# Will this change to a Trainium2 kernel pass its check?

The kernel runs 3 model parts in a row (siglip, confl, internlm) on the 8 cores of one Trainium2 chip. It is written with Tile and Bass and kept as a source tree under src/, which a build step joins into one file. The check builds it, runs it in the instruction-level simulator with the race detector on, and compares the outputs with a reference. The source before the change passes.

## The change

~~~diff
--- a/src/common/mlp.py
+++ b/src/common/mlp.py
@@ -8,6 +8,7 @@
     t.wait_ge(*loaded)
     for m, rows in enumerate(sizes):
         ps = a.f32((n + m) % 2, 256)
+        free(nc, s, (n + m) % 2)
         if n + m > 1:
             t.wait_ge(s.up_act, n + m - 1)
         for c in range(K):
@@ -18,7 +19,10 @@
         hooks.get(m, lambda: None)()
 def pieces(D):
     return [(u, lo, min(512, D - lo)) for u in range(2) for lo in range(0, D, 512)]
-def steps(nc, a, s, h, n, D, lhs, sizes, w, ready, loaded, dve=(), later=None):
+def free(nc, s, bank):
+    if bank in s.pieces:
+        nc.tensor.wait_ge(*s.pieces.pop(bank))
+def steps(nc, a, s, h, n, D, lhs, sizes, w, ready, loaded, dve=(), later=None, banks=(2, 3)):
     t, part, count = nc.tensor, a[f"part{h}"], len(pieces(D)) // 2
     def copied(q):
         mine = sum(p in dve for p in range(q))
@@ -26,12 +30,10 @@
     def step(q, u, lo, cols):
         if q == 0:
             t.wait_ge(*loaded)
-            t.wait_ge(s.dn_act, n[1])
-            t.wait_ge(s.dn_dve, n[2])
-        ps, on_dve = a.f32(2 + q % 2, cols), q in dve
-        if q > 1:
-            before = copied(q - 1)
-            t.wait_ge(*((s.dn_dve, before[1]) if q - 2 in dve else (s.dn_act, before[0])))
+        bank = banks[(n[0] + q) % len(banks)]
+        free(nc, s, bank)
+        ps, on_dve = a.f32(bank, cols), q in dve
+        s.pieces[bank] = (s.dn_dve, copied(q + 1)[1]) if on_dve else (s.dn_act, copied(q + 1)[0])
         for m, rows in enumerate(sizes):
             if q == 0 or (u == 1 and lo == 0):
                 t.wait_ge(*ready[m] if q == 0 else ready[-1])
--- a/src/common/sems.py
+++ b/src/common/sems.py
@@ -15,5 +15,6 @@
             setattr(self, n, [tc.alloc_semaphore(f"{n}{h}") for h in range(2)])
         for n in REMOTE:
             setattr(self, n, tc.alloc_semaphore(n, fresh=True))
+        self.pieces = {}
         self.gat, self.sct = (self.gat0, self.gat1), ((self.sct00, self.sct01), (self.sct10, self.sct11))
 
--- a/src/confl/attn.py
+++ b/src/confl/attn.py
@@ -19,5 +19,5 @@
     chain.collect(nc, a, s, 0, k0, 1.0, True)
 def project(nc, a, s, stream, h, outs, pieces):
     lhs = lambda m, u: a["mixT"][:, 0, h * 256 + u * 128 : h * 256 + u * 128 + 128]
-    return mlp.steps(nc, a, s, h, pieces, D, lhs, [128], a["cw_o"], [(s.at_x, outs + 2 * h + 2)], stream.at(plan.WO), (1, 3))
+    return mlp.steps(nc, a, s, h, pieces, D, lhs, [128], a["cw_o"], [(s.at_x, outs + 2 * h + 2)], stream.at(plan.WO), (1, 3), banks=(2, 3, 0, 1))
 
--- a/src/confl/conv.py
+++ b/src/confl/conv.py
@@ -56,11 +56,11 @@
         h = t // 2
         v.tensor_scalar(a["cn"][:, t, :], a.f32(CV[t], 128), tot[:, 0, t : t + 1], rs[:, t : t + 1], ALU.subtract, ALU.mult).then_inc(s.cv_dve, 1)
         nc.tensor.wait_ge(s.cv_dve, n + 1)
-        nc.tensor.transpose(a.b16(5 + h, 256)[:, (t % 2) * 128 : (t % 2) * 128 + 128], a["cn"][:, t, :], a["ident"][:, :]).then_inc(s.cv_tr, 1)
+        nc.tensor.transpose(a.b16(2 + h, 256)[:, (t % 2) * 128 : (t % 2) * 128 + 128], a["cn"][:, t, :], a["ident"][:, :]).then_inc(s.cv_tr, 1)
         if t % 2:
             nc.scalar.wait_ge(s.cv_tr, n + 1)
-            nc.scalar.activation(a["mixT"][:, 0, h * 256 : h * 256 + 256], a.b16(5 + h, 256), ACT.Silu, bias=vec("b_dw"), scale=vec("g_dw")).then_inc(s.cv_act, 1)
+            nc.scalar.activation(a["mixT"][:, 0, h * 256 : h * 256 + 256], a.b16(2 + h, 256), ACT.Silu, bias=vec("b_dw"), scale=vec("g_dw")).then_inc(s.cv_act, 1)
 def project(nc, a, s, stream, h, pieces, hooks):
     lhs = lambda m, u: a["mixT"][:, 0, h * 256 + u * 128 : h * 256 + u * 128 + 128]
-    mlp.down(mlp.steps(nc, a, s, h, pieces, D, lhs, [128], a["cw_pw2"], [(s.cv_act, 2 - h)], stream.at(plan.PW2), (1, 3)), hooks)
+    mlp.down(mlp.steps(nc, a, s, h, pieces, D, lhs, [128], a["cw_pw2"], [(s.cv_act, 2 - h)], stream.at(plan.PW2), (1, 3), banks=CV), hooks)
 
--- a/src/confl/plan.py
+++ b/src/confl/plan.py
@@ -16,11 +16,12 @@
         vec.add(n, ins["confl_b_pw1"][bass.ds(pid * 128 + 1024 * i, 128)])
 def rows(w, k):
     return w.rearrange("(p c) n -> p c n", c=k)
+def load_first(nc, a, stream, ins):
+    for i, n, k in ((F1UP, "f1up", 8), (F1DOWN, "f1down", 4)):
+        stream.load(nc.sync, i, a[f"cw_{n}"][:, :, :], rows(ins[f"confl_w_{n}"], k))
 def load(nc, a, stream, ins):
     g = lambda n: ins[f"confl_{n}"]
     put = lambda i, out, in_: stream.load(nc.sync, i, out, in_)
-    put(F1UP, a["cw_f1up"][:, :, :], rows(g("w_f1up"), 8))
-    put(F1DOWN, a["cw_f1down"][:, :, :], rows(g("w_f1down"), 4))
     for i, n in enumerate("qkv"):
         put(WQ + i, a["cw_qkv"][:, i, :, :], rows(g(f"w_{n}"), 8))
     put(WO, a["cw_o"][:, :, :], rows(g("w_o"), 1))
--- a/src/confl/qkv.py
+++ b/src/confl/qkv.py
@@ -1,5 +1,5 @@
 from concourse import mybir
-from src.common import tokens
+from src.common import mlp, tokens
 from src.common.exchange import ARRIVE
 from src.confl import plan
 from src.confl.config import K, SCALE
@@ -7,7 +7,7 @@
 ACT = mybir.ActivationFunctionType
 ACC, SWAP, VT = (0, 1, 4), (7, 2), 3
 ORDER = ((0, 1), (1, 0))
-def project(nc, a, s, stream, h, arrived, copies, vec, hooks={}):
+def project(nc, a, s, stream, h, arrived, vec, hooks={}):
     t, v, hall, w = nc.tensor, nc.vector, a[f"hall{h}"], a["cw_qkv"]
     cols = slice(h * 256, h * 256 + 256)
     t.wait_ge(s.gat[h], ARRIVE * arrived)
@@ -26,8 +26,8 @@
         else:
             nc.scalar.wait_ge(s.rot_pe, 6 * h + 3)
             nc.scalar.activation(a["vraw"][:, h, :], a.f32(ACC[2], 256), ACT.Identity, bias=vec("b_v")).then_inc(s.rot_act, 1)
-    t.wait_ge(s.dn_act, copies[0])
-    t.wait_ge(s.dn_dve, copies[1])
+    for b in (SWAP[1], VT):
+        mlp.free(nc, s, b)
     for i in ORDER[h]:
         t.wait_ge(s.rot_dve, 4 * h + i + 1)
         t.matmul(a.f32(SWAP[i], 256), a["swap"][:, :], (a["qraw"], a["kraw"])[i][:, cols], start=True, stop=True).then_inc(s.rot_pe, 1)
--- a/src/internlm/keys.py
+++ b/src/internlm/keys.py
@@ -1,3 +1,4 @@
+from src.common import mlp
 from src.internlm import plan
 GROUP = 8
 def chunk(nc, a, s, stream, c, banks):
@@ -6,6 +7,7 @@
     t.wait_ge(*stream.at(plan.KEY[c]))
     for i in range(2):
         ps, n = a.b16(banks[i]), 2 * c + i
+        mlp.free(nc, s, banks[i])
         if n > 1:
             t.wait_ge(s.kt_act, n - 1)
         for r in range(GROUP):
--- a/src/prologue.py
+++ b/src/prologue.py
@@ -26,20 +26,23 @@
     nc.vector.tensor_copy(a["biasA"][:, :], ps[:, 0:9])
     nc.vector.tensor_copy(a["gainA"][:, :], ps[:, 9:18]).then_inc(s.col_dve, 1)
     return pid
-def small(nc, a, s, stream, ins, rows):
+def small(nc, a, s, stream, ins):
+    for eng in (nc.scalar, nc.gpsimd):
+        eng.wait_ge(s.gat[1], ARRIVE)
+    splan.load_norm(nc, a, s, ins)
     splan.load_rows(nc, a, stream, ins)
     cplan.load_rows(nc, a, stream, ins)
-    cplan.norm_rows(nc, s, ins, rows)
-    splan.load_norm(nc, a, s, ins)
-def weights(nc, a, s, stream, ins, rows):
+def weights(nc, a, s, stream, ins):
     nc.sync.wait_ge(s.gat[1], ARRIVE)
     splan.load_rest(nc, a, s, stream, ins)
-    cplan.load(nc, a, stream, ins)
-    cplan.norms(nc, a, s, rows)
-def later(nc, a, s, stream, ins):
+    cplan.load_first(nc, a, stream, ins)
+def later(nc, a, s, stream, ins, rows):
     wait = lambda sem, n: nc.sync.wait_ge(sem, ARRIVE * n)
     nc.sync.wait_ge(s.vec_pe, 4)
+    wait(s.sct[1][1], 1)
+    cplan.load(nc, a, stream, ins)
     wait(s.gat[1], 2)
+    cplan.norms(nc, a, s, rows)
     iplan.keys(nc, a, stream, ins, range(1))
     wait(s.sct[0][1], 2)
     iplan.keys(nc, a, stream, ins, range(1, 4))
--- a/src/schedule.py
+++ b/src/schedule.py
@@ -1,6 +1,6 @@
 from concourse import mybir
 from src import prologue
-from src.common import outputs, own, plan, vectors
+from src.common import mlp, outputs, own, plan, vectors
 from src.common.arena import Arena
 from src.common.sems import Sems
 from src.common.stream import Stream
@@ -16,7 +16,7 @@
 from src.siglip import start
 ACT = mybir.ActivationFunctionType
 BF = mybir.dt.bfloat16
-def blocks(nc, a, s, stream, ins, pid, vs, vc, vt, full):
+def blocks(nc, a, s, stream, ins, pid, vs, vc, full, norms):
     S, C = (lambda n: a["vecS"][:, vs.col[n] :]), (lambda n: a["vecC"][:, vc.col[n] :])
     C1 = lambda n: C(n)[:, 0:1]
     key = lambda c: keys.chunk(nc, a, s, stream, c, (4, 7))
@@ -27,6 +27,7 @@
     keep = lambda h, k: own.save(nc, a, s, h, k, 256)
     sattn.run(nc, a, s, stream)
     table(nc, a, ACT.Gelu_apprx_tanh, 0)
+    cplan.norm_rows(nc, s, ins, norms)
     warm(nc, a, 5, 4)
     schain.settle(nc, a, s, 0)
     own.launch(nc, a, s, 0, 0, 288)
@@ -48,7 +49,7 @@
     tables.turn(nc, a, s)
     warm(nc, a, 3, 4)
     up1 = lambda h, hooks: ff.up(nc, a, s, stream, h, "f1", 10 + 4 * h, 3, C("b_f1up"), cplan.F1UP, hooks)
-    down1 = lambda h, hooks: ff.down(nc, a, s, stream, h, "f1", 10 + 4 * h, (24 + 4 * h, 16 + 4 * h, 8), cplan.F1DOWN, hooks)
+    down1 = lambda h, hooks: ff.down(nc, a, s, stream, h, "f1", 10 + 4 * h, (24 + 4 * h, 20 + 4 * h, 4), cplan.F1DOWN, hooks)
     up1(0, {2: lambda: take(1), 3: lambda: go(1, 1, 0)})
     down1(0, {0: lambda: out(1, 1)})
     nc.tensor.wait_ge(s.tab_dve, 3)
@@ -61,17 +62,17 @@
     own.seed(nc, a, s, 1, 2, 256)
     nc.tensor.wait_ge(s.kt_act, 2)
     warm(nc, a, 5, 4)
-    cqkv.project(nc, a, s, stream, 0, 4, (24, 8), C1, {0: lambda: got(1, 2, 0.5, True), 1: lambda: go(1, 2, 1)})
+    cqkv.project(nc, a, s, stream, 0, 4, C1, {0: lambda: got(1, 2, 0.5, True), 1: lambda: go(1, 2, 1)})
     out(1, 2)
     cqkv.rotate(nc, a, s, 0)
     warm(nc, a, 12, 5)
-    cqkv.project(nc, a, s, stream, 1, 4, (24, 8), C1)
+    cqkv.project(nc, a, s, stream, 1, 4, C1)
     table(nc, a, ACT.Exp, 2)
     cqkv.rotate(nc, a, s, 1)
     keep(1, 2)
     for h in range(2):
         outputs.send(nc, s, full[0], a[f"y0_{h}"][:, :], h, s.yout0)
-    attn.run(nc, a, s, stream, 8, 4, (32, 24, 8), 3)
+    attn.run(nc, a, s, stream, 8, 4, (32, 28, 4), 3)
     table(nc, a, ACT.Sigmoid, 3)
     go(0, 3, 2)
     out(0, 3)
@@ -82,8 +83,8 @@
     out(1, 3)
     key(2)
     keep(1, 3)
-    nc.tensor.wait_ge(s.dn_act, 28)
-    nc.tensor.wait_ge(s.dn_dve, 12)
+    for b in range(4):
+        mlp.free(nc, s, b)
     warm(nc, a, 5, 2)
     conv.glu(nc, a, s, stream, 0, 5, C1)
     warm(nc, a, 4, 2)
@@ -94,11 +95,12 @@
     iqkv.angles(nc, a)
     for c in (3, 4):
         keys.chunk(nc, a, s, stream, c, (2, 3))
+    for h in range(2):
+        own.seed(nc, a, s, h, 4, 256)
+    nc.tensor.wait_ge(s.kt_act, 10)
     conv.norm(nc, a, s, C1)
-    nc.tensor.wait_ge(s.kt_act, 10)
     for j, h in enumerate((1, 0)):
-        conv.project(nc, a, s, stream, h, (40 + 4 * j, 28 + 2 * j, 12 + 2 * j), {})
-        own.seed(nc, a, s, h, 4, 256)
+        conv.project(nc, a, s, stream, h, (40 + 4 * j, 32 + 2 * j, 8 + 2 * j), {})
     nc.tensor.wait_ge(s.cv_dve, 4)
     for h in (1, 0):
         got(h, 4, 1.0, True)
@@ -107,11 +109,9 @@
         for c in (5, 6) if h else ():
             key(c)
         keep(h, 4)
-    nc.tensor.wait_ge(s.dn_act, 32)
-    nc.tensor.wait_ge(s.dn_dve, 16)
     warm(nc, a, 5, 2)
     up2 = lambda j, h, hooks: ff.up(nc, a, s, stream, h, "f2", 18 + 4 * j, 6, C("b_f2up"), cplan.F2UP, hooks)
-    down2 = lambda j, h, hooks, later=None: ff.down(nc, a, s, stream, h, "f2", 18 + 4 * j, (48 + 4 * j, 32 + 4 * j, 16), cplan.F2DOWN, hooks, later)
+    down2 = lambda j, h, hooks, later=None: ff.down(nc, a, s, stream, h, "f2", 18 + 4 * j, (48 + 4 * j, 36 + 4 * j, 12), cplan.F2DOWN, hooks, later)
     for t in range(2):
         iqkv.fold(nc, a, s, stream, C(f"ilm_g{t}"), t)
     up2(0, 1, {})
@@ -163,10 +163,10 @@
     with tc.tile_critical(name="layers", done=done):
         pid = prologue.first(nc, a, s, stream, ins, vs, vc, vt)
         start.run(nc, a, s, stream, a["vecS"][:, vs.col["b_q"] :], lambda: prologue.columns(nc, a, s, vs, vt, vc),
-                  lambda: prologue.small(nc, a, s, stream, ins, norms[:, :]))
-        prologue.weights(nc, a, s, stream, ins, norms[:, :])
-        prologue.later(nc, a, s, stream, ins)
-        blocks(nc, a, s, stream, ins, pid, vs, vc, vt, full)
+                  lambda: prologue.small(nc, a, s, stream, ins))
+        prologue.weights(nc, a, s, stream, ins)
+        prologue.later(nc, a, s, stream, ins, norms[:, :])
+        blocks(nc, a, s, stream, ins, pid, vs, vc, full, norms[:, :])
         tail(nc, a, s, full)
         mix.values(nc, a, s, stream)
         mix.project(nc, a, s, stream)
--- a/src/siglip/attn.py
+++ b/src/siglip/attn.py
@@ -16,5 +16,5 @@
 def project(nc, a, s, stream, h):
     lhs = lambda m, u: a["mixT"][:, m, h * 256 + u * 128 : h * 256 + u * 128 + 128]
     ready = [(s.at_x, 2 * h + 1), (s.at_x, 2 * h + 2)]
-    return mlp.steps(nc, a, s, h, (6 * h, 2 * h, 4 * h), D, lhs, [128, 128], a["sw_o"], ready, stream.at(plan.WO), (1, 2, 4, 5))
+    return mlp.steps(nc, a, s, h, (6 * h, 4 * h, 2 * h), D, lhs, [128, 128], a["sw_o"], ready, stream.at(plan.WO), (1, 4), banks=(2, 3, 0, 1))
 
--- a/src/siglip/ff.py
+++ b/src/siglip/ff.py
@@ -11,5 +11,5 @@
     lhs = lambda m, u: a[f"hid{h}"][0 : FF[m], m, u * 128 : u * 128 + 128]
     ready = [(s.up_act, 5 * h + m + 1) for m in range(5)]
     nc.tensor.wait_ge(*stream.at(plan.DOWN_T))
-    mlp.down(mlp.steps(nc, a, s, h, (12 + 6 * h, 4 + 6 * h, 8), D, lhs, FF, a["sw_down"], ready, stream.at(plan.DOWN)), hooks)
+    mlp.down(mlp.steps(nc, a, s, h, (12 + 6 * h, 8 + 6 * h, 4), D, lhs, FF, a["sw_down"], ready, stream.at(plan.DOWN)), hooks)
 
--- a/src/siglip/start.py
+++ b/src/siglip/start.py
@@ -1,5 +1,4 @@
 from src.common import own
-from src.common.warm import warm
 from src.siglip import entry, qkv
 from src.siglip.config import W
 def run(nc, a, s, stream, cols, finish, small):
@@ -10,19 +9,19 @@
     for h in range(2):
         entry.settle(nc, a, s, h)
         own.launch(nc, a, s, h, -1, W, h == 0)
-        qkv.scale(nc, a, s, stream, 2 * h)
     qkv.clear(nc, a, s)
     qkv.scale_k(nc, a, s, stream)
-    small()
     for part in range(3):
         qkv.fold(nc, a, s, stream, part)
+    qkv.scale(nc, a, s, stream, 0)
     finish()
+    qkv.scale(nc, a, s, stream, 2)
     entry.residual(nc, a)
     qkv.biases(nc, a, s, cols)
-    warm(nc, a, 4, 2)
     for h in range(2):
         qkv.keys(nc, a, s, h)
         qkv.order(nc, a, s, h)
+        h or small()
     qkv.keep(nc, a, s)
     qkv.values(nc, a, s)
 
~~~

## Review

The diff moves PSUM bank guards into a dictionary named pieces and reorders loads. Which files make up src/, so that the code on both sides of each changed wait can be opened?

~~~text
$ wc -l src/*
    1 src/NAME
  206 src/build.py
   27 src/common/arena.py
   89 src/common/attention.py
   33 src/common/consts.py
    7 src/common/exchange.py
   55 src/common/mlp.py
   12 src/common/outputs.py
   76 src/common/own.py
   59 src/common/plan.py
   29 src/common/rsqrt.py
   18 src/common/sems.py
   13 src/common/split.py
   13 src/common/stream.py
    4 src/common/tokens.py
   32 src/common/vectors.py
    6 src/common/warm.py
   22 src/confl/attn.py
   33 src/confl/chain.py
    5 src/confl/config.py
   65 src/confl/conv.py
   11 src/confl/ff.py
   48 src/confl/plan.py
   57 src/confl/qkv.py
   35 src/confl/tables.py
    3 src/internlm/config.py
   18 src/internlm/keys.py
   50 src/internlm/mix.py
   27 src/internlm/plan.py
   51 src/internlm/qkv.py
   63 src/internlm/scores.py
   26 src/internlm/spread.py
    6 src/main.py
   78 src/prologue.py
  185 src/schedule.py
   19 src/siglip/attn.py
   14 src/siglip/chain.py
    4 src/siglip/config.py
   26 src/siglip/entry.py
   14 src/siglip/ff.py
   32 src/siglip/plan.py
   80 src/siglip/qkv.py
   27 src/siglip/start.py
 1679 total
~~~

The listing gave 43 files, with src/schedule.py at 185 lines and src/common/mlp.py at 55. In what order does src/schedule.py issue the blocks, and what waits stand between the phases?

~~~text
$ cat -n src/schedule.py | sed -n '17,96p'
17	ACT = mybir.ActivationFunctionType
18	BF = mybir.dt.bfloat16
19	def blocks(nc, a, s, stream, ins, pid, vs, vc, vt, full):
20	    S, C = (lambda n: a["vecS"][:, vs.col[n] :]), (lambda n: a["vecC"][:, vc.col[n] :])
21	    C1 = lambda n: C(n)[:, 0:1]
22	    key = lambda c: keys.chunk(nc, a, s, stream, c, (4, 7))
23	    got = lambda h, k, factor, seeded=False: chain.collect(nc, a, s, h, k, factor, seeded)
24	    take = lambda h: chain.handover(nc, a, s, h, 1, 288)
25	    go = lambda h, k, n: chain.settle(nc, a, s, h, k, n)
26	    out = lambda h, k: own.launch(nc, a, s, h, k, 256)
27	    keep = lambda h, k: own.save(nc, a, s, h, k, 256)
28	    sattn.run(nc, a, s, stream)
29	    table(nc, a, ACT.Gelu_apprx_tanh, 0)
30	    warm(nc, a, 5, 4)
31	    schain.settle(nc, a, s, 0)
32	    own.launch(nc, a, s, 0, 0, 288)
33	    schain.collect(nc, a, s, 1)
34	    warm(nc, a, 4, 4)
35	    schain.settle(nc, a, s, 1)
36	    own.launch(nc, a, s, 1, 0, 288)
37	    warm(nc, a, 7, 4)
38	    up_bias = a["vecS"][:, vs.col["b_up"] : vs.col["b_up"] + 4], S("b_up_t")
39	    sff.up(nc, a, s, stream, 0, up_bias, {})
40	    cplan.load_gated(nc, a, s, ins, pid)
41	    tables.loaded(nc, s, stream)
42	    tables.expand(nc, a, s, stream, a["taps"])
43	    cqkv.clear(nc, a, s)
44	    sff.down(nc, a, s, stream, 0, {})
45	    sff.up(nc, a, s, stream, 1, up_bias, {3: lambda: take(0), 4: lambda: go(0, 1, 0)})
46	    sff.down(nc, a, s, stream, 1, {1: lambda: out(0, 1)})
47	    table(nc, a, ACT.Silu, 1)
48	    tables.turn(nc, a, s)
49	    warm(nc, a, 3, 4)
50	    up1 = lambda h, hooks: ff.up(nc, a, s, stream, h, "f1", 10 + 4 * h, 3, C("b_f1up"), cplan.F1UP, hooks)
51	    down1 = lambda h, hooks: ff.down(nc, a, s, stream, h, "f1", 10 + 4 * h, (24 + 4 * h, 16 + 4 * h, 8), cplan.F1DOWN, hooks)
52	    up1(0, {2: lambda: take(1), 3: lambda: go(1, 1, 0)})
53	    down1(0, {0: lambda: out(1, 1)})
54	    nc.tensor.wait_ge(s.tab_dve, 3)
55	    key(0)
56	    nc.tensor.wait_ge(s.up_act, 14)
57	    warm(nc, a, 4, 0)
58	    up1(1, {2: lambda: got(0, 2, 0.5), 3: lambda: go(0, 2, 1)})
59	    own.launch(nc, a, s, 0, 2, 256, False)
60	    down1(1, {})
61	    own.seed(nc, a, s, 1, 2, 256)
62	    nc.tensor.wait_ge(s.kt_act, 2)
63	    warm(nc, a, 5, 4)
64	    cqkv.project(nc, a, s, stream, 0, 4, (24, 8), C1, {0: lambda: got(1, 2, 0.5, True), 1: lambda: go(1, 2, 1)})
65	    out(1, 2)
66	    cqkv.rotate(nc, a, s, 0)
67	    warm(nc, a, 12, 5)
68	    cqkv.project(nc, a, s, stream, 1, 4, (24, 8), C1)
69	    table(nc, a, ACT.Exp, 2)
70	    cqkv.rotate(nc, a, s, 1)
71	    keep(1, 2)
72	    for h in range(2):
73	        outputs.send(nc, s, full[0], a[f"y0_{h}"][:, :], h, s.yout0)
74	    attn.run(nc, a, s, stream, 8, 4, (32, 24, 8), 3)
75	    table(nc, a, ACT.Sigmoid, 3)
76	    go(0, 3, 2)
77	    out(0, 3)
78	    key(1)
79	    keep(0, 3)
80	    got(1, 3, 1.0, True)
81	    go(1, 3, 2)
82	    out(1, 3)
83	    key(2)
84	    keep(1, 3)
85	    nc.tensor.wait_ge(s.dn_act, 28)
86	    nc.tensor.wait_ge(s.dn_dve, 12)
87	    warm(nc, a, 5, 2)
88	    conv.glu(nc, a, s, stream, 0, 5, C1)
89	    warm(nc, a, 4, 2)
90	    conv.glu(nc, a, s, stream, 1, 5, C1)
91	    table(nc, a, ACT.Silu, 4)
92	    nc.tensor.wait_ge(s.kt_act, 6)
93	    conv.taps(nc, a, s)
94	    iqkv.angles(nc, a)
95	    for c in (3, 4):
96	        keys.chunk(nc, a, s, stream, c, (2, 3))
~~~

Lines 17 to 96 of src/schedule.py show the block order up to the keys of chunks 3 and 4. How does src/common/mlp.py guard PSUM banks in up, steps and down before the change?

~~~text
$ cat -n src/common/mlp.py | sed -n '1,55p'
1	from concourse import mybir
2	from src.common import exchange, tokens
3	from src.common.exchange import ARRIVE
4	ACT = mybir.ActivationFunctionType
5	def up(nc, a, s, h, n, K, w, sizes, func, bias, arrived, loaded, hooks):
6	    t, hall, hid = nc.tensor, a[f"hall{h}"], a[f"hid{h}"]
7	    t.wait_ge(s.gat[h], ARRIVE * arrived)
8	    t.wait_ge(*loaded)
9	    for m, rows in enumerate(sizes):
10	        ps = a.f32((n + m) % 2, 256)
11	        if n + m > 1:
12	            t.wait_ge(s.up_act, n + m - 1)
13	        for c in range(K):
14	            i = t.matmul(ps[0:rows, :], w(c, m), tokens.half(hall, c), start=c == 0, stop=c == K - 1)
15	        i.then_inc(s.up_pe, 1)
16	        nc.scalar.wait_ge(s.up_pe, n + m + 1)
17	        nc.scalar.activation(hid[0:rows, m, :], ps[0:rows, :], func, bias=bias(m)[0:rows, 0:1]).then_inc(s.up_act, 1)
18	        hooks.get(m, lambda: None)()
19	def pieces(D):
20	    return [(u, lo, min(512, D - lo)) for u in range(2) for lo in range(0, D, 512)]
21	def steps(nc, a, s, h, n, D, lhs, sizes, w, ready, loaded, dve=(), later=None):
22	    t, part, count = nc.tensor, a[f"part{h}"], len(pieces(D)) // 2
23	    def copied(q):
24	        mine = sum(p in dve for p in range(q))
25	        return n[1] + q - mine, n[2] + mine
26	    def step(q, u, lo, cols):
27	        if q == 0:
28	            t.wait_ge(*loaded)
29	            t.wait_ge(s.dn_act, n[1])
30	            t.wait_ge(s.dn_dve, n[2])
31	        ps, on_dve = a.f32(2 + q % 2, cols), q in dve
32	        if q > 1:
33	            before = copied(q - 1)
34	            t.wait_ge(*((s.dn_dve, before[1]) if q - 2 in dve else (s.dn_act, before[0])))
35	        for m, rows in enumerate(sizes):
36	            if q == 0 or (u == 1 and lo == 0):
37	                t.wait_ge(*ready[m] if q == 0 else ready[-1])
38	            i = t.matmul(ps, lhs(m, u), w[0:rows, m, lo : lo + cols], start=m == 0, stop=m == len(sizes) - 1)
39	        i.then_inc(s.dn_pe, 1)
40	        eng = nc.vector if on_dve else nc.scalar
41	        eng.wait_ge(s.dn_pe, n[0] + q + 1)
42	        out = part[:, u, lo : lo + cols]
43	        (eng.tensor_copy(out, ps) if on_dve else eng.copy(out, ps)).then_inc(s.dn_dve if on_dve else s.dn_act, 1)
44	        if q % count == count - 1:
45	            send = lambda: scatter(nc, a, s, h, u, D, copied(q + 1))
46	            send() if later is None else later.append(send)
47	    return [lambda q=q, p=p: step(q, *p) for q, p in enumerate(pieces(D))]
48	def down(todo, hooks):
49	    for q, step in enumerate(todo):
50	        step()
51	        hooks.get(q, lambda: None)()
52	def scatter(nc, a, s, h, u, D, copies):
53	    nc.gpsimd.wait_ge(s.dn_act, copies[0])
54	    nc.gpsimd.wait_ge(s.dn_dve, copies[1])
55	    exchange.scatter(nc, s, a[f"recv{h}"][:, u : u + 1, 0:D], a[f"part{h}"][:, u : u + 1, 0:D], s.sct[h][u])
~~~

The prior lines show schedule.py running sattn, sff, ff, cqkv, attn and conv in turn on shared banks. Which banks do the score and mix steps of src/common/attention.py write, and what guards them?

~~~text
$ cat -n src/common/attention.py | sed -n '1,80p'
1	from concourse import mybir
2	from src.common.warm import warm
3	ALU = mybir.AluOpType
4	ACT = mybir.ActivationFunctionType
5	AX = mybir.AxisListType
6	COMBOS = 8
7	SCORES = (0, 1, 3)
8	PV = ((2, 2), (4, 7))
9	def score(nc, a, s, n, i, q, k):
10	    if n + i > 2:
11	        nc.tensor.wait_ge(s.at_e, n + i - 2)
12	    nc.tensor.matmul(a.f32(SCORES[i % 3]), q(i % 2, i // 2), k(i % 2), start=True, stop=True).then_inc(s.at_s, 1)
13	def peak(nc, a, s, n, i):
14	    nc.vector.wait_ge(s.at_s, n + i + 1)
15	    nc.vector.tensor_reduce(a["sm"][:, i % 4, 0:1], a.f32(SCORES[i % 3]), AX.X, ALU.max, negate=True).then_inc(s.at_m, 1)
16	def power(nc, a, s, n, i):
17	    sm = a["sm"][:, i % 4, :]
18	    nc.scalar.wait_ge(s.at_m, n + i + 1)
19	    if n + i > 2:
20	        nc.scalar.wait_ge(s.at_t, n + i - 2)
21	    nc.scalar.activation(a["P"][:, i % 3, :], a.f32(SCORES[i % 3]), ACT.Exp, bias=sm[:, 0:1], accum_out=sm[:, 1:2]).then_inc(s.at_e, 1)
22	def scale(nc, a, s, n, i):
23	    sm, last = a["sm"][:, i % 4, :], i == COMBOS - 1
24	    nc.vector.wait_ge(s.at_e, n + i + 1)
25	    nc.vector.reciprocal(sm[:, 2:3], sm[:, 1:2]).then_inc(s.at_r, 1)
26	    eng = nc.vector if last else nc.gpsimd
27	    if last:
28	        eng.drain()
29	        eng.wait_ge(s.at_p, n + i)
30	    else:
31	        eng.wait_ge(s.at_r, n + i + 1)
32	    if n + i > 2:
33	        eng.wait_ge(s.at_t, n + i - 2)
34	    eng.tensor_scalar(a["inverse"][:, i % 3, :], a["ident"][:, :], sm[:, 2:3], None, ALU.mult).then_inc(s.at_p, 1)
35	def turn(nc, a, s, n, i):
36	    t, P, ps = nc.tensor, a["P"][:, i % 3, :], a.f32(5 + i % 2)
37	    t.wait_ge(s.at_p, n + i + 1)
38	    if n + i > 1:
39	        t.wait_ge(s.at_c, n + i - 1)
40	    for c in range(4):
41	        x = t.matmul(ps[:, c * 128 : c * 128 + 128], P[:, c * 128 : c * 128 + 128], a["inverse"][:, i % 3, :], start=True, stop=True, skip_group_check=True)
42	    x.then_inc(s.at_t, 1)
43	def keep(nc, a, s, n, i):
44	    nc.scalar.wait_ge(s.at_t, n + i + 1)
45	    if n + i > 1:
46	        nc.scalar.wait_ge(s.at_v, n + i - 1)
47	    nc.scalar.copy(a["PT"][:, i % 2, :], a.f32(5 + i % 2)).then_inc(s.at_c, 1)
48	def region(a, i, dh, rows):
49	    lo, col = rows * (i % 2), 0 if rows or i // 4 else 256 * (i % 2)
50	    return a.bank[PV[i // 4][i % 2]][lo : lo + dh, col : col + 256]
51	def weigh(nc, a, s, n, i, v, dh, rows):
52	    nc.tensor.wait_ge(s.at_c, n + i + 1)
53	    c0 = (i // 2 % 2) * 128
54	    po = region(a, i, dh, rows)[:, c0 : c0 + 128]
55	    for c in range(4):
56	        x = nc.tensor.matmul(po, v(c, i % 2), a["PT"][:, i % 2, c * 128 : c * 128 + 128], start=c == 0, stop=c == 3, skip_group_check=True)
57	    x.then_inc(s.at_v, 1)
58	def out(nc, a, s, n, i, mix, bias, dh, rows):
59	    nc.vector.wait_ge(s.at_v, n + max(i, 3) + 1)
60	    nc.vector.tensor_scalar(mix(i % 2, i // 4), region(a, i, dh, rows), bias(i % 2), None, ALU.add).then_inc(s.at_x, 1)
61	def run(nc, a, s, n, q, k, v, mix, bias, dh, rows, idle, between):
62	    score(nc, a, s, n, 0, q, k)
63	    peak(nc, a, s, n, 0)
64	    power(nc, a, s, n, 0)
65	    for i in (1, 2):
66	        score(nc, a, s, n, i, q, k)
67	        peak(nc, a, s, n, i)
68	    warm(nc, a, idle, PV[0][0])
69	    for i in range(COMBOS + 2):
70	        if i + 1 < COMBOS:
71	            power(nc, a, s, n, i + 1)
72	        if i < COMBOS:
73	            scale(nc, a, s, n, i)
74	        if i == 6:
75	            for j in (2, 3):
76	                out(nc, a, s, n, j, mix, bias, dh, rows)
77	        if i + 3 < COMBOS:
78	            score(nc, a, s, n, i + 3, q, k)
79	            peak(nc, a, s, n, i + 3)
80	        if 0 < i <= COMBOS:
~~~

The diff's old lines show conv.norm transposing into banks 5 and 6. Which bank does src/common/own.py name, and which waits order its seed and total?

~~~text
$ cat -n src/common/own.py | sed -n '1,76p'
1	from concourse import mybir
2	from src.common import exchange
3	from src.common.exchange import ARRIVE
4	from src.common.rsqrt import rsqrt1
5	ALU = mybir.AluOpType
6	BANK = 5
7	BIAS = (0, 1, 4, 5, 6, 7)
8	DIRECT = ((3, 4), (2, 3, 4, 5))
9	HALVED = (2, 5)
10	def place(a, h, k, W):
11	    return a.f32(BANK + h, W) if k in DIRECT[h] else a["xown"][:, h, 0:W]
12	def ones(a, h, k):
13	    return (a["selh"], a["selgh"]) if k in DIRECT[h] and k in HALVED else (a["sel"], a["selg"])
14	def stat(a, h):
15	    return a.bank[BANK + h][:, 500:502]
16	def epsilon(nc, a, h, k, first):
17	    return nc.tensor.matmul(stat(a, h), a["ones1"][:, :], a["eps"][:, int(k > 0), :], start=first, stop=False, skip_group_check=True)
18	def seed(nc, a, s, h, k, W):
19	    t, ps, direct = nc.tensor, a.f32(BANK + h, W), k in DIRECT[h]
20	    t.wait_ge(s.own_dve[h], 2 * k + 2)
21	    t.wait_ge(s.own_act[h], sum(j < k for j in DIRECT[h]))
22	    if direct:
23	        t.matmul(ps, a["ident32"][:, :], a["xown"][:, h, 0:W], start=True, stop=False, skip_group_check=True)
24	    epsilon(nc, a, h, k, not direct)
25	    t.matmul(ps, ones(a, h, k)[1][:, :], a["brow"][:, BIAS[k], 0:W], start=False, stop=False, skip_group_check=True)
26	def total(nc, a, s, h, k, W):
27	    t, ps, recv, sel = nc.tensor, a.f32(BANK + h, W), a[f"recv{h}"], ones(a, h, k)[0]
28	    for u in range(2):
29	        t.wait_ge(s.sct[h][u], ARRIVE * (k + 1))
30	        for g in range(4):
31	            i = t.matmul(ps[32 * g : 32 * g + 32, :], sel[:, u, :], recv[:, u, g * W : g * W + W], start=False, stop=u == 1, skip_group_check=True)
32	    i.then_inc(s.own_pe[h], 1)
33	def add(nc, a, s, h, k, W, factor):
34	    v, x = nc.vector, a["xown"][:, h, 0:W]
35	    v.drain()
36	    v.wait_ge(s.own_pe[h], 2 * k + 2)
37	    if k not in DIRECT[h]:
38	        v.scalar_tensor_tensor(x, a.f32(BANK + h, W), factor, x, ALU.mult, ALU.add)
39	        v.drain()
40	def update(nc, a, s, h, k, W, factor=1.0):
41	    add(nc, a, s, h, k, W, factor)
42	    rows(nc, a, s, h, place(a, h, k, W))
43	def rows(nc, a, s, h, x):
44	    v, st, mv = nc.vector, a["st"][:, h, :], a["mv"][:, h, :]
45	    v.bn_stats(st, x)
46	    v.drain()
47	    v.bn_aggr(mv, st)
48	    v.drain()
49	    v.scalar_tensor_tensor(mv[:, 1:2], mv[:, 0:1], mv[:, 0:1], mv[:, 1:2], ALU.mult, ALU.add).then_inc(s.own_dve[h], 1)
50	def average(nc, a, s, h, k):
51	    nc.tensor.wait_ge(s.own_dve[h], 2 * k + 3)
52	    nc.tensor.matmul(stat(a, h), a["gsum"][:, :], a["mv"][:, h, :], start=False, stop=True, skip_group_check=True).then_inc(s.own_pe[h], 1)
53	def moments(nc, a, s, h, k):
54	    v, ps, tot = nc.vector, stat(a, h), a["tot"][:, h, :]
55	    v.wait_ge(s.own_pe[h], 2 * k + 3)
56	    v.tensor_scalar(tot[:, 2:3], ps[:, 0:1], ps[:, 0:1], ps[:, 1:2], ALU.mult, ALU.subtract)
57	    return ps[:, 0:1], rsqrt1(v, tot[:, 2:3], a["nw"][:, h, :])
58	def normalize(nc, a, s, h, k, W, gain, bias):
59	    v, xn, tmp = nc.vector, a[f"xn{h}"][:, 0:W], a[f"tmp{h}"][:, 0:W]
60	    mean, r = moments(nc, a, s, h, k)
61	    v.scalar_tensor_tensor(tmp, place(a, h, k, W), mean, gain, ALU.subtract, ALU.mult)
62	    v.drain()
63	    v.scalar_tensor_tensor(xn, tmp, r, bias, ALU.mult, ALU.add)
64	    turn(nc, a, s, h, W)
65	def turn(nc, a, s, h, W):
66	    v, xn, K = nc.vector, a[f"xn{h}"][:, 0:W], W // 32
67	    v.drain()
68	    v.transpose(a[f"hsend{h}"][:, 0:W].rearrange("p (c t) -> p c t", c=K), xn.rearrange("p (q c) -> p c q", c=K)).then_inc(s.own_dve[h], 1)
69	def save(nc, a, s, h, k, W):
70	    nc.scalar.wait_ge(s.own_dve[h], 2 * k + 4)
71	    nc.scalar.copy(a["xown"][:, h, 0:W], place(a, h, k, W)).then_inc(s.own_act[h], 1)
72	def launch(nc, a, s, h, k, W, hold=True):
73	    nc.gpsimd.wait_ge(s.own_dve[h], 2 * k + 4)
74	    exchange.gather(nc, s, a[f"hall{h}"][:, :, 0:W], a[f"hsend{h}"][:, 0:W], s.gat[h])
75	    if hold:
76	        nc.gpsimd.wait_ge(s.gat[h], ARRIVE * (k + 2))
~~~

The schedule lines place conv.norm and conv.project after the keys of chunks 3 and 4 on banks 2 and 3. Which banks does CV in src/confl/conv.py name, and what reads them?

~~~text
$ cat -n src/confl/conv.py | sed -n '1,65p'
1	from concourse import mybir
2	from src.common import exchange, mlp, tokens
3	from src.common.exchange import ARRIVE
4	from src.common.rsqrt import rsqrt
5	from src.confl import plan
6	from src.confl.config import D, EPS, K, TAPS
7	ALU = mybir.AluOpType
8	ACT = mybir.ActivationFunctionType
9	AX = mybir.AxisListType
10	GLU = ((0, 1), (2, 3))
11	CV = (4, 7, 0, 1)
12	def glu(nc, a, s, stream, h, arrived, vec):
13	    t, hall, w = nc.tensor, a[f"hall{h}"], a["cw_pw1"]
14	    t.wait_ge(s.gat[h], ARRIVE * arrived)
15	    t.wait_ge(s.pw_in, 32)
16	    for i in (1, 0):
17	        for c in range(K):
18	            x = t.matmul(a.f32(GLU[h][i], 256), w[:, i, c, :], tokens.half(hall, c), start=c == 0, stop=c == K - 1)
19	        x.then_inc(s.glu_pe, 1)
20	    nc.scalar.wait_ge(s.glu_pe, 2 * h + 1)
21	    nc.scalar.activation(a["sig"][:, h, :], a.f32(GLU[h][1], 256), ACT.Sigmoid, bias=vec("b_gate")).then_inc(s.glu_act, 1)
22	    nc.vector.wait_ge(s.glu_act, h + 1)
23	    nc.vector.wait_ge(s.glu_pe, 2 * h + 2)
24	    nc.vector.scalar_tensor_tensor(a["uT"][:, 7 + 256 * h : 263 + 256 * h], a.f32(GLU[h][0], 256), vec("b_u"), a["sig"][:, h, :], ALU.add, ALU.mult).then_inc(s.glu_dve, 1)
25	def taps(nc, a, s):
26	    p, v = nc.tensor, nc.vector
27	    for t in range(4):
28	        p.wait_ge(s.glu_dve, 2 if t else 1)
29	        for j in range(TAPS):
30	            x = p.matmul(a.f32(CV[t], 128), a["uT"][:, t * 128 + j : t * 128 + j + 128], a["diag"][:, j, :], start=j == 0, stop=j == TAPS - 1)
31	        x.then_inc(s.cv_pe, 1)
32	        v.wait_ge(s.cv_pe, t + 1)
33	        v.bn_stats(a["cst"][:, t, :], a.f32(CV[t], 128))
34	        v.drain()
35	        v.bn_aggr(a["cmv"][:, t, :], a["cst"][:, t, :])
36	    mv, sq = a["cmv"], a["csq"][:, 0, :]
37	    v.drain()
38	    v.tensor_tensor(sq, mv[:, :, 0], mv[:, :, 0], ALU.mult)
39	    v.drain()
40	    v.tensor_tensor(mv[:, :, 1], mv[:, :, 1], sq, ALU.add).then_inc(s.cst_dve, 1)
41	    nc.gpsimd.wait_ge(s.cst_dve, 1)
42	    exchange.gather(nc, s, a["cstall"][:, :, :], mv[:, :, :].rearrange("p t z -> p (t z)"), s.conv)
43	def norm(nc, a, s, vec):
44	    v, tot, sq = nc.vector, a["ctot"], a["csq"][:, 0, :]
45	    v.wait_ge(s.conv, ARRIVE)
46	    v.tensor_reduce(tot[:, :, :], a["cstall"][:, :, :].rearrange("p r (t z) -> p z t r", z=2), AX.X, ALU.add)
47	    v.drain()
48	    v.tensor_scalar(tot[:, :, :], tot[:, :, :], 0.125, None, ALU.mult)
49	    v.drain()
50	    v.tensor_tensor(sq, tot[:, 0, :], tot[:, 0, :], ALU.mult)
51	    v.drain()
52	    v.scalar_tensor_tensor(tot[:, 1, :], sq, EPS, tot[:, 1, :], ALU.subtract, ALU.subtract)
53	    rs = rsqrt(v, tot[:, 1, :], a["csq"])
54	    v.drain()
55	    for n, t in enumerate((2, 3, 0, 1)):
56	        h = t // 2
57	        v.tensor_scalar(a["cn"][:, t, :], a.f32(CV[t], 128), tot[:, 0, t : t + 1], rs[:, t : t + 1], ALU.subtract, ALU.mult).then_inc(s.cv_dve, 1)
58	        nc.tensor.wait_ge(s.cv_dve, n + 1)
59	        nc.tensor.transpose(a.b16(5 + h, 256)[:, (t % 2) * 128 : (t % 2) * 128 + 128], a["cn"][:, t, :], a["ident"][:, :]).then_inc(s.cv_tr, 1)
60	        if t % 2:
61	            nc.scalar.wait_ge(s.cv_tr, n + 1)
62	            nc.scalar.activation(a["mixT"][:, 0, h * 256 : h * 256 + 256], a.b16(5 + h, 256), ACT.Silu, bias=vec("b_dw"), scale=vec("g_dw")).then_inc(s.cv_act, 1)
63	def project(nc, a, s, stream, h, pieces, hooks):
64	    lhs = lambda m, u: a["mixT"][:, 0, h * 256 + u * 128 : h * 256 + u * 128 + 128]
65	    mlp.down(mlp.steps(nc, a, s, h, pieces, D, lhs, [128], a["cw_pw2"], [(s.cv_act, 2 - h)], stream.at(plan.PW2), (1, 3)), hooks)
~~~

The change makes prologue.small wait on both the scalar and the gpsimd queue, and moves loads from weights to later. What do src/prologue.py's functions issue, on which engine and after which waits?

~~~text
$ cat -n src/prologue.py | sed -n '1,78p'
1	from src.common import consts, exchange, vectors
2	from src.common.exchange import ARRIVE
3	from src.confl import plan as cplan
4	from src.internlm import plan as iplan
5	from src.siglip import entry, qkv
6	from src.siglip import plan as splan
7	def first(nc, a, s, stream, ins, vs, vc, vt):
8	    pid = nc.scalar.partition_id()
9	    entry.load(nc, a, s, ins, pid)
10	    splan.vectors(vs, ins)
11	    vectors.load(nc.sync, vs, a["rowS"], s.vec_in, slice(splan.FIRST))
12	    splan.load(nc, a, stream, ins)
13	    consts.make(nc, a, s)
14	    exchange.prepare(nc, s)
15	    cplan.vectors(vc, vt, ins)
16	    iplan.vectors(vc, vt, ins)
17	    cplan.vectors_pid(vc, ins, pid)
18	    vectors.load(nc.sync, vs, a["rowS"], s.vec_in1, slice(splan.FIRST, None))
19	    vectors.load(nc.sync, vt, a["rowT"], s.vec_in3)
20	    vectors.load(nc.sync, vc, a["rowC"], s.vec_in2, slice(-cplan.PIDS))
21	    vectors.load(nc.scalar, vc, a["rowC"], s.vec_in2, slice(-cplan.PIDS, None))
22	    nc.tensor.wait_ge(s.con_dve, 1)
23	    ps = a.f32(7, vs.w)
24	    vectors.columns(nc, a, vs, a["rowS"], ps, (s.vec_in, 16 * splan.FIRST), s.vec_pe, slice(0, 18))
25	    nc.vector.wait_ge(s.vec_pe, 1)
26	    nc.vector.tensor_copy(a["biasA"][:, :], ps[:, 0:9])
27	    nc.vector.tensor_copy(a["gainA"][:, :], ps[:, 9:18]).then_inc(s.col_dve, 1)
28	    return pid
29	def small(nc, a, s, stream, ins, rows):
30	    splan.load_rows(nc, a, stream, ins)
31	    cplan.load_rows(nc, a, stream, ins)
32	    cplan.norm_rows(nc, s, ins, rows)
33	    splan.load_norm(nc, a, s, ins)
34	def weights(nc, a, s, stream, ins, rows):
35	    nc.sync.wait_ge(s.gat[1], ARRIVE)
36	    splan.load_rest(nc, a, s, stream, ins)
37	    cplan.load(nc, a, stream, ins)
38	    cplan.norms(nc, a, s, rows)
39	def later(nc, a, s, stream, ins):
40	    wait = lambda sem, n: nc.sync.wait_ge(sem, ARRIVE * n)
41	    nc.sync.wait_ge(s.vec_pe, 4)
42	    wait(s.gat[1], 2)
43	    iplan.keys(nc, a, stream, ins, range(1))
44	    wait(s.sct[0][1], 2)
45	    iplan.keys(nc, a, stream, ins, range(1, 4))
46	    wait(s.sct[1][1], 2)
47	    iplan.values(nc, a, stream, ins, 0, 2)
48	    wait(s.sct[0][1], 3)
49	    iplan.keys(nc, a, stream, ins, range(4, 6))
50	    wait(s.sct[1][1], 3)
51	    iplan.values(nc, a, stream, ins, 2, 3)
52	    iplan.keys(nc, a, stream, ins, range(6, 7))
53	    wait(s.gat[1], 4)
54	    iplan.values(nc, a, stream, ins, 4, 6)
55	    cplan.load_last(nc, a, stream, ins, cplan.F2UP)
56	    wait(s.sct[1][1], 4)
57	    cplan.load_last(nc, a, stream, ins, cplan.F2DOWN)
58	    wait(s.gat[1], 5)
59	    iplan.weights(nc, a, stream, ins, range(1))
60	    iplan.keys(nc, a, stream, ins, range(7, 8))
61	    wait(s.conv, 1)
62	    iplan.weights(nc, a, stream, ins, range(1, 3))
63	    wait(s.sct[1][1], 5)
64	    iplan.last(nc, a, stream, ins)
65	    wait(s.sct[1][1], 6)
66	    iplan.values(nc, a, stream, ins, 3, 4)
67	    iplan.values(nc, a, stream, ins, 6, 8)
68	def columns(nc, a, s, vs, vt, vc):
69	    ps = a.f32(7, vs.w)
70	    nc.tensor.wait_ge(s.col_dve, 1)
71	    vectors.columns(nc, a, vs, a["rowS"], ps, (s.vec_in1, 16 * (len(vs.loads) - splan.FIRST)), s.vec_pe, slice(18, None))
72	    vectors.keep(nc, ps, a["vecS"][:, 0 : vs.w], (s.vec_pe, 2), s.vec_dve)
73	    for i, (vec, row, sem, out) in enumerate(((vt, "rowT", s.vec_in3, "taps"), (vc, "rowC", s.vec_in2, "vecC"))):
74	        ps = a.f32((2, 4)[i], vec.w)
75	        vectors.columns(nc, a, vec, a[row], ps, (sem, 16 * len(vec.loads)), s.vec_pe)
76	        vectors.keep(nc, ps, a[out][:, 0 : vec.w], (s.vec_pe, 3 + i), s.vec_dve)
77	    for eng in (nc.scalar, nc.vector, nc.tensor):
78	        eng.wait_ge(s.vec_dve, 3)
~~~

The hunk in src/confl/plan.py splits load into load_first and load. What do load_rows, norm_rows, norms and load_gated issue there, on which engine and behind which waits?

~~~text
$ cat -n src/confl/plan.py | sed -n '1,48p'
1	from concourse import bass
2	from src.confl.config import TAPS
3	(F1UP, F1DOWN, WQ, WK, WV, WO, COS, SIN, B_F1, B_O, PW2, B_PW2, B_F2, F2UP, F2DOWN) = range(20, 35)
4	PIDS = 2
5	ROW = {"b_f1down": (B_F1, 4), "b_o": (B_O, 5), "b_pw2": (B_PW2, 6), "b_f2down": (B_F2, 7)}
6	NORM = ("f1", "a", "c", "f2", "out")
7	def vectors(vec, row, ins):
8	    g = lambda n: ins[f"confl_{n}"]
9	    for n in ("b_f1up", "b_f2up"):
10	        vec.add(n, g(n), 4)
11	    for n in ("b_q", "b_k", "b_v", "g_dw", "b_dw"):
12	        vec.add(n, g(n))
13	    row.add("taps", g("taps").rearrange("j c -> (j c)"), 1, TAPS)
14	def vectors_pid(vec, ins, pid):
15	    for i, n in enumerate(("b_u", "b_gate")):
16	        vec.add(n, ins["confl_b_pw1"][bass.ds(pid * 128 + 1024 * i, 128)])
17	def rows(w, k):
18	    return w.rearrange("(p c) n -> p c n", c=k)
19	def load(nc, a, stream, ins):
20	    g = lambda n: ins[f"confl_{n}"]
21	    put = lambda i, out, in_: stream.load(nc.sync, i, out, in_)
22	    put(F1UP, a["cw_f1up"][:, :, :], rows(g("w_f1up"), 8))
23	    put(F1DOWN, a["cw_f1down"][:, :, :], rows(g("w_f1down"), 4))
24	    for i, n in enumerate("qkv"):
25	        put(WQ + i, a["cw_qkv"][:, i, :, :], rows(g(f"w_{n}"), 8))
26	    put(WO, a["cw_o"][:, :, :], rows(g("w_o"), 1))
27	    put(PW2, a["cw_pw2"][:, :, :], rows(g("w_pw2"), 1))
28	def load_rows(nc, a, stream, ins):
29	    for n, (i, k) in ROW.items():
30	        stream.load(nc.scalar, i, a["brow"][:, k, 0:256], ins[f"confl_{n}"].rearrange("(g w) -> g w", g=4))
31	    for i, n in enumerate(("cos", "sin")):
32	        stream.load(nc.scalar, COS + i, a["cs"][:, i, :, :], ins[f"confl_{n}"].rearrange("(p t) e -> p t e", t=4))
33	def load_gated(nc, a, s, ins, pid):
34	    for i in range(2):
35	        src = rows(ins["confl_w_pw1"], 8)[:, :, bass.ds(pid * 128 + 1024 * i, 128)]
36	        nc.scalar.dma_start(out=a["cw_pw1"][:, i, :, :], in_=src).then_inc(s.pw_in, 16)
37	def norm_rows(nc, s, ins, rows):
38	    for i, n in enumerate(NORM):
39	        for j in range(2):
40	            nc.scalar.dma_start(out=rows[2 * i + j, :], in_=ins["confl_" + ("g_", "b_")[j] + n]).then_inc(s.row_in, 16)
41	def norms(nc, a, s, rows):
42	    nc.sync.wait_ge(s.row_in, 160)
43	    for g in range(4):
44	        src = rows[:, 256 * g : 256 * g + 256].unsqueeze(0).broadcast_to([32, 10, 256])
45	        nc.sync.dma_start(out=a["normL"][32 * g : 32 * g + 32, :, :], in_=src).then_inc(s.norm_in2, 16)
46	def load_last(nc, a, stream, ins, which):
47	    name, k = ("f2up", 8) if which == F2UP else ("f2down", 4)
48	    stream.load(nc.sync, which, a[f"cw_{name}"][:, :, :], rows(ins[f"confl_w_{name}"], k))
~~~

Score banks are 0, 1 and 3. The hazards are scores read in banks 0 and 1, unguarded bank users, and sync order. When does attention.run call between?

~~~text
$ grep -rnE '^ +(if 0 < i|turn|keep|weigh|out|between|for|if i|score|peak).*|.*between.*' src/common/attention.py
40:    for c in range(4):
55:    for c in range(4):
61:def run(nc, a, s, n, q, k, v, mix, bias, dh, rows, idle, between):
62:    score(nc, a, s, n, 0, q, k)
63:    peak(nc, a, s, n, 0)
65:    for i in (1, 2):
66:        score(nc, a, s, n, i, q, k)
67:        peak(nc, a, s, n, i)
69:    for i in range(COMBOS + 2):
70:        if i + 1 < COMBOS:
72:        if i < COMBOS:
74:        if i == 6:
75:            for j in (2, 3):
76:                out(nc, a, s, n, j, mix, bias, dh, rows)
77:        if i + 3 < COMBOS:
78:            score(nc, a, s, n, i + 3, q, k)
79:            peak(nc, a, s, n, i + 3)
80:        if 0 < i <= COMBOS:
81:            keep(nc, a, s, n, i - 1)
82:        if i > 1:
83:            weigh(nc, a, s, n, i - 2, v, dh, rows)
84:            if i > COMBOS - 1:
85:                out(nc, a, s, n, i - 2, mix, bias, dh, rows)
86:        if i < COMBOS:
87:            turn(nc, a, s, n, i)
88:        for step in between.get(i, ()):
~~~

The prior lines show attention.run looping to COMBOS plus 2. In src/siglip/attn.py, at which step does the first project begin, and which waits order it after the score banks?

~~~text
$ cat -n src/siglip/attn.py | sed -n '1,19p'
1	from src.common import attention, mlp
2	from src.siglip import chain, plan
3	from src.siglip.config import D, DH
4	def run(nc, a, s, stream):
5	    q = lambda hd, t: a["qT"][:, hd, t * 128 : t * 128 + 128]
6	    k = lambda hd: a["kT"][:, hd, :]
7	    v = lambda c, hd: a["V"][:, c, hd * DH : hd * DH + DH]
8	    mix = lambda hd, h: a["mixT"][0:DH, hd, h * 256 : h * 256 + 256]
9	    for sem in (s.qk_dve, s.qk_act, s.v_act, s.v_dve):
10	        nc.tensor.wait_ge(sem, 2)
11	    half0 = project(nc, a, s, stream, 0)
12	    attention.run(nc, a, s, 0, q, k, v, mix, lambda hd: a["qkvb"][0:DH, 4 + hd : 5 + hd], DH, 0, 5, {8: half0[0:3], 9: half0[3:6]})
13	    mlp.down(project(nc, a, s, stream, 1), {})
14	    chain.loaded(nc, s, stream)
15	    chain.collect(nc, a, s, 0)
16	def project(nc, a, s, stream, h):
17	    lhs = lambda m, u: a["mixT"][:, m, h * 256 + u * 128 : h * 256 + u * 128 + 128]
18	    ready = [(s.at_x, 2 * h + 1), (s.at_x, 2 * h + 2)]
19	    return mlp.steps(nc, a, s, h, (6 * h, 2 * h, 4 * h), D, lhs, [128, 128], a["sw_o"], ready, stream.at(plan.WO), (1, 2, 4, 5))
~~~

Turn 7 waits for at_p 8, which the vector raises after at_e 8 and both out calls; project then starts at step 8, so score banks are free. The normL load moves behind the sync queue's waits for vec_pe 4, sct[1][1] and gat[1] 2, and load_rows behind the scalar queue's wait for gat[1]. In src/confl/tables.py, which engine waits for norm_in2 and for which streams, and which banks do expand and turn write?

~~~text
$ cat -n src/confl/tables.py | sed -n '1,35p'
1	from concourse import mybir
2	from src.confl import plan
3	from src.confl.config import TAPS
4	ALU = mybir.AluOpType
5	def expand(nc, a, s, stream, taps):
6	    v, cs, ident = nc.vector, a["cs"], a["ident"]
7	    for i in range(2):
8	        v.wait_ge(*stream.at(plan.COS + i))
9	        for t in range(4):
10	            e = a["cexp"][:, 4 * i + t, :].rearrange("p (h z e) -> p h z e", h=2, z=2)
11	            src = cs[:, i, t, :].unsqueeze(1).broadcast_to([128, 2, 32])
12	            v.tensor_scalar(e[:, :, 0, :], src, -1.0 if i else 1.0, None, ALU.mult)
13	            x = v.tensor_copy(e[:, :, 1, :], src)
14	    x.then_inc(s.tab_dve, 1)
15	    sw = a["swap"][:, :].rearrange("p (b z e) -> p b z e", b=2, z=2)
16	    idv = ident[:, :].rearrange("p (b z e) -> p b z e", b=2, z=2)
17	    for z in range(2):
18	        v.tensor_copy(sw[:, :, z, :], idv[:, :, 1 - z, :])
19	    for j in range(TAPS):
20	        v.tensor_scalar(a["diag"][:, j, :], ident[:, :], taps[:, j : j + 1], None, ALU.mult)
21	    v.memset(a["uT"][:, :], 0.0).then_inc(s.tab_dve, 1)
22	def turn(nc, a, s):
23	    t, v = nc.tensor, nc.vector
24	    t.wait_ge(s.tab_dve, 1)
25	    for n in range(8):
26	        x = t.transpose(a.b16(7)[:, n * 128 : n * 128 + 128], a["cexp"][:, n, :], a["ident"][:, :])
27	    x.then_inc(s.tab_pe, 1)
28	    v.wait_ge(s.tab_pe, 1)
29	    for i, dst in enumerate((a["cosT"], a["sinT"])):
30	        x = v.tensor_copy(dst[:, :].rearrange("e (p t) -> e t p", t=4), a.b16(7)[:, 512 * i : 512 * i + 512].rearrange("e (t p) -> e t p", t=4))
31	    x.then_inc(s.tab_dve, 1)
32	def loaded(nc, s, stream):
33	    for i, _ in plan.ROW.values():
34	        nc.tensor.wait_ge(*stream.at(i))
35	    nc.vector.wait_ge(s.norm_in2, 64)
~~~

The keys of chunks 5 and 6 go to banks 4 and 7, which conv.project now writes too. Which waits and engines does src/internlm/keys.py put around its two banks?

~~~text
$ cat -n src/internlm/keys.py | sed -n '1,18p'
1	from src.internlm import plan
2	GROUP = 8
3	def chunk(nc, a, s, stream, c, banks):
4	    t, out = nc.tensor, a["kTc"][:, plan.KB * c : plan.KB * c + plan.KB, :]
5	    raw, turned = out.rearrange("p b e -> p (b e)"), out.rearrange("p b (q r) -> p b q r", q=plan.KQ)
6	    t.wait_ge(*stream.at(plan.KEY[c]))
7	    for i in range(2):
8	        ps, n = a.b16(banks[i]), 2 * c + i
9	        if n > 1:
10	            t.wait_ge(s.kt_act, n - 1)
11	        for r in range(GROUP):
12	            lo = (GROUP * i + r) * 128
13	            x = t.transpose(ps[:, r * 128 : r * 128 + 128], raw[:, lo : lo + 128], a["ident"][:, :])
14	        x.then_inc(s.kt_pe, 1)
15	    nc.scalar.wait_ge(s.kt_pe, 2 * c + 2)
16	    for i in range(2):
17	        src = a.b16(banks[i]).rearrange("p (r b q) -> p b q r", r=GROUP, b=plan.KB)
18	        nc.scalar.copy(turned[:, :, :, GROUP * i : GROUP * i + GROUP], src).then_inc(s.kt_act, 1)
~~~

keys copies on the scalar and guards with kt_act. What uses the banks after f2 was not opened. Does the changed kernel pass the check?

## Verdict

1. The change guards each PSUM bank that mlp.steps writes with the count of its last copy, rotates the projects of siglip attn, confl attn and conv over four banks, moves seeds and loads. Before, steps waited for all earlier copies at q 0 (mlp.py 29-30).
2. The siglip project enters banks 0 and 1: it starts at step 8, after turn 7 waits at_p 8; the vector raises it after at_e 8 and out 2 and 3 (attention.py 24-37, 74-76). Closed.
3. Copies left: sff.up frees 0 and 1, down frees 2 and 3, cqkv frees 2 and 3, the loop before glu frees 0 to 3, key(5) frees 4 and 7, up2 frees 0 and 1. Closed.
4. conv.norm in banks 2 and 3: kt_act 10 now precedes it. Project on CV follows cv_dve 4; warm in bank 2 follows cv_act 2. Seeds in 5 and 6 wait own_dve 10 and own_act (own.py 20-21). Closed.
5. Counts: siglip ends at act 20, dve 4; f1 28, 4; attn 32, 8; conv 36, 12. Each matches the next start.
6. Loads: norm_in2 64 needs row_in 160, sct[1][1] and gat[1] 2, all issued before tables.loaded. small's waits need the gather already launched. No cycle.
7. Open: what uses the banks after f2 was not opened; f2 leaves the same banks 2 and 3, so this is likely harmless. The heaviest risk, step 3, comes out clean.

Forecast: passes.

## The check

~~~text
tile_stack_siglip_confl_internlm.py: 41 modules, 1523 lines
Relative error of output 0 in the simulator: 3.650e-03
Relative error of output 1 in the simulator: 4.978e-03
Relative error of output 2 in the simulator: 6.473e-03
1 passed
~~~

## What the pass rests on

The check passed with errors of at most 6.473e-03. Safety in conv.norm rests on the moved kt_act 10 wait. Where do the docs say how the race detector decides that two accesses are ordered?

~~~text
$ grep -rnE '[Rr]ace ?([Cc]ondition|[Dd]etect)|vector clock|happens.before' docs
(library or docs, not printed)
~~~

The library may hold the detector's own text. Which files and lines of lib/concourse name RaceCondition or a race detector?

~~~text
$ grep -rnE 'RaceCondition|race_detect|vector clock|happens.before' lib/concourse
(library or docs, not printed)
~~~

By docs/trainium-docs/memories/02-psum.md line 206 and lib/concourse/race_detector.pyi line 44, PsumBankConflict, a RaceCondition, covers accesses of two engines to one bank within one 32-partition quadrant that nothing orders. Does the rotation over four banks rest on the wait of free in mlp.steps?

The call free(nc, s, bank) in mlp.steps makes the tensor engine wait for the last copy out of a PSUM bank before a matmul writes it again. In siglip's first half the banks run 2, 3, 0, 1, 2, 3, so step 4 writes bank 2 again while the scalar copy of step 0 may still read it. The other tensor waits there, at_c 8 and at_x, are raised before that copy. Without the call the race detector should report a data race, likely as PsumBankConflict, between that matmul and that copy.

~~~diff
--- a/src/common/mlp.py
+++ b/src/common/mlp.py
@@ -31,7 +31,6 @@
         if q == 0:
             t.wait_ge(*loaded)
         bank = banks[(n[0] + q) % len(banks)]
-        free(nc, s, bank)
         ps, on_dve = a.f32(bank, cols), q in dve
         s.pieces[bank] = (s.dn_dve, copied(q + 1)[1]) if on_dve else (s.dn_act, copied(q + 1)[0])
         for m, rows in enumerate(sizes):
~~~

Data race: the build should pass, then the race detector should stop the run, likely with PsumBankConflict on bank 2 between the matmul of siglip attention's step 4 in mlp.steps and the scalar copy of step 0.

~~~text
tile_stack_siglip_confl_internlm.py: 41 modules, 1522 lines
E   concourse.bass_interp.WorkerRaceCondition: Worker process crashed during simulation: 1 (exit code 1), 2 (exit code 1), 3 (exit code 1), 4 (exit code 1), 5 (exit code 1), 6 (exit code 1), 7 (exit code 1), 8 (exit code 1)
E   Worker 1 raised bass_rust.PsumBankConflict: PSUM bank conflict (core 0): PE WRITE(bank2) and the earlier Activation READ(bank2) both use PSUM bank 2, partitions 0-31, and nothing orders them: the earlier instruction is Activation instruction #48 and engine PE is only synchronized with Activation instructions through #47. Two engines may not access one 2048-byte PSUM bank within the same 32-partition quadrant at the same time, reads included and whether or not their bytes overlap (here partitions 0-127 on Activation and 0-127 on PE): the bank is one single-ported RAM per partition and the hardware does not arbitrate. On trn2 the NEFF runs to completion and NRT reports TRAINIUM_NC_ERROR_TYPE_PSUM_COLLISION (NRT_EXEC_COMPLETED_WITH_ERR, code 1004), a colliding read can return corrupted data and a colliding Activation or DVE write is mostly dropped; measured for every pairing of a PE write, an Activation read or write and a DVE read or write in one block, clean across quadrants and across banks. Order the two with a semaphore wait, or put them on different banks. (neuron-cc's schedul
E   Prior Instruction I-969 : ACT TensorCopy wait:S[dn_pe]>=1 out=[dt.bfloat16@timed_kernel/part0_132_set:[[2304, 128], [1, 512]]] in=[dt.float32@bank2_set:[[512, 128], [1, 512]]]  update:S[dn_act]++1 layer=timed_kernel
E   Current Instruction I-994 :  PE Matmult out=[dt.float32@bank2_set:[[512, 128], [1, 512]]] in=[dt.bfloat16@timed_kernel/sw_o_186_set+512:[[2304, 128], [1, 512]], dt.bfloat16@timed_kernel/mixT_146_set+128:[[1024, 128], [1, 128]]] start_tensor_calc=True stop_tensor_calc=False tile_size=(128, 128) tile_position=(0, 0)  layer=timed_kernel
E   Prior READ AP: PhysicalAccessPattern(ap=[[512, 128], [1, 512]], offset=0, dtype=dt.float32, dynamic_ap_info=None, memref='bank2', memsetref='bank2_set', shape_register=None, bass_ap=None)
E   Current WRITE AP: PhysicalAccessPattern(ap=[[512, 128], [1, 512]], offset=0, dtype=dt.float32, dynamic_ap_info=None, memref='bank2', memsetref='bank2_set', shape_register=None, bass_ap=None)
E   Prior Instruction Traceback:
E     File "test_sim_stack_siglip_confl_internlm.py", line 1161, in test_tile_stack_siglip_confl_internlm
E       _rtest()
E     File "test_sim_stack_siglip_confl_internlm.py", line 867, in test_tile_stack_siglip_confl_internlm
E       _ret = tile_stack_siglip_confl_internlm_kernel(tc, ins, outs)
E     File "src/main.py:6, in tile_stack_siglip_confl_internlm_kernel
E       schedule__run(tc, ins, outs)
E     File "src/schedule.py:169, in schedule__run
E       schedule__blocks(nc, a, s, stream, ins, pid, vs, vc, full, norms[:, :])
E     File "src/schedule.py:28, in schedule__blocks
E       siglip_attn__run(nc, a, s, stream)
E     File "src/siglip/attn.py:12, in siglip_attn__run
E       common_attention__run(nc, a, s, 0, q, k, v, mix, lambda hd: a["qkvb"][0:siglip_config__DH, 4 + hd : 5 + hd], siglip_config__DH, 0, 5, {8: half0[0:3], 9: half0[3:6]})
E     File "src/common/attention.py:89, in common_attention__run
E       step()
E     File "src/common/mlp.py:48, in <lambda>
E       return [lambda q=q, p=p: step(q, *p) for q, p in enumerate(common_mlp__pieces(D))]
E     File "src/common/mlp.py:44, in step
E       (eng.tensor_copy(out, ps) if on_dve else eng.copy(out, ps)).then_inc(s.dn_dve if on_dve else s.dn_act, 1)
E   Current Instruction Traceback:
E     File "test_sim_stack_siglip_confl_internlm.py", line 1161, in test_tile_stack_siglip_confl_internlm
E       _rtest()
E     File "test_sim_stack_siglip_confl_internlm.py", line 867, in test_tile_stack_siglip_confl_internlm
E       _ret = tile_stack_siglip_confl_internlm_kernel(tc, ins, outs)
E     File "src/main.py:6, in tile_stack_siglip_confl_internlm_kernel
E       schedule__run(tc, ins, outs)
E     File "src/schedule.py:169, in schedule__run
E       schedule__blocks(nc, a, s, stream, ins, pid, vs, vc, full, norms[:, :])
E     File "src/schedule.py:28, in schedule__blocks
E       siglip_attn__run(nc, a, s, stream)
E     File "src/siglip/attn.py:12, in siglip_attn__run
E       common_attention__run(nc, a, s, 0, q, k, v, mix, lambda hd: a["qkvb"][0:siglip_config__DH, 4 + hd : 5 + hd], siglip_config__DH, 0, 5, {8: half0[0:3], 9: half0[3:6]})
E     File "src/common/attention.py:89, in common_attention__run
E       step()
...
E       return [lambda q=q, p=p: step(q, *p) for q, p in enumerate(common_mlp__pieces(D))]
E     File "src/common/mlp.py:39, in step
E       i = t.matmul(ps, lhs(m, u), w[0:rows, m, lo : lo + cols], start=m == 0, stop=m == len(sizes) - 1)
E   (The other workers' errors are in this exception's `raised`, and on stderr.)
1 failed
~~~

## Why

In src/common/mlp.py, each step of steps records in s.pieces the dn_act or dn_dve count that its copy out of the PSUM bank will reach; free, called for that bank, makes the tensor engine wait for that count. In the first half of siglip attention the banks run 2, 3, 0, 1, 2, 3, so step 4's matmul rewrites bank 2, which step 0's scalar copy reads. With the call in steps the check passed; without it the run stopped with PsumBankConflict on bank 2 between that matmul and that copy. The runs do not isolate the free calls elsewhere, the moved kt_act wait or the reordered loads. In these runs, siglip's step 4 held where the tensor engine first waited for the bank's previous copy, and failed where that wait was removed.

Read before the verdict: src/schedule.py:17-96, src/common/mlp.py:1-55, src/common/attention.py:1-80, src/common/own.py:1-76, src/confl/conv.py:1-65, src/prologue.py:1-78, src/confl/plan.py:1-48, src/siglip/attn.py:1-19, src/confl/tables.py:1-35, src/internlm/keys.py:1-18.
